# Will this change to a Trainium2 kernel pass its check?

The kernel runs 3 model parts in a row (gte, moonl, ernie) on the 8 cores of one Trainium2 chip. It is written with Tile and Bass and kept as a source tree under src/, which a build step joins into one file. The check builds it, runs it in the instruction-level simulator with the race detector on, and compares the outputs with a reference. The source before the change passes.

## The change

~~~diff
--- a/src/common/stream.py
+++ b/src/common/stream.py
@@ -1,5 +1,5 @@
 from src.common.sems import RING
-WINDOW = 4
+WINDOW = 6
 def load(name, dst, src):
     return (name, dst, src)
 def gate(sem, count):
@@ -23,7 +23,10 @@
 def landed(k, engine, name):
     for i in k.at[name][-RING:]:
         engine.wait_ge(k.s.ring[i % RING], 16 * (i // RING + 1))
-def rows(name, dst, src, tiles, step):
-    view = src[:, :].rearrange("(t p) n -> p t n", p=128)
-    return [load(name, dst[:, t : min(t + step, tiles)], view[:, t : min(t + step, tiles)]) for t in range(0, tiles, step)]
+def pieces(name, dst, src, tiles, cols):
+    _, t_all, n_all = dst.shape
+    return [load(name, dst[:, t : min(t + tiles, t_all), n : n + cols], src[:, t : min(t + tiles, t_all), n : n + cols])
+            for n in range(0, n_all, cols) for t in range(0, t_all, tiles)]
+def by_row(k, name):
+    return k.ins[name][:, :].rearrange("(t p) n -> p t n", p=128)
 
--- a/src/ernie/loads.py
+++ b/src/ernie/loads.py
@@ -1,20 +1,22 @@
 from concourse import bass
-from src.common.stream import load, rows
+from src.common.stream import by_row, load, pieces
 def cache(k, name, dst, source):
     half = k.pid % 2
-    src = k.ins[source][:, :, :, :].rearrange("(i c x) h (p t) d -> c x h i p (t d)", c=4, x=2, p=128)[bass.ds(k.pid // 2, 1)].squeeze(0)
-    return [load(name, dst[:, 3 * j + i].rearrange("p t d -> p (t d)"), src[bass.ds(core, 1), bass.ds(half, 1), i].squeeze(0).squeeze(0))
+    src = k.ins[source][:, :, :, :].rearrange("(i c x) h (t p) d -> c x h i p t d", c=4, x=2, p=128)[bass.ds(k.pid // 2, 1)].squeeze(0)
+    return [load(name, dst[:, 3 * j + i], src[bass.ds(core, 1), bass.ds(half, 1), i].squeeze(0).squeeze(0))
             for j, core in enumerate((half, 1 - half)) for i in range(3)]
 def keys(k):
     return cache(k, "kc", k.e.kc, "ernie_k_past")
 def values(k):
     return cache(k, "vc", k.e.vc, "ernie_v_past")
 def proj(k):
-    e, ins = k.e, k.ins
-    return rows("ewk", e.ewk, ins["ernie_w_k"], 8, 8) + rows("ewv", e.ewv, ins["ernie_w_v"], 8, 8) + rows("ewq", e.ewq, ins["ernie_w_q"], 8, 2)
+    e = k.e
+    small = pieces("ewk", e.ewk[:], by_row(k, "ernie_w_k"), 8, 128) + pieces("ewv", e.ewv[:], by_row(k, "ernie_w_v"), 8, 128)
+    return small + pieces("ewq", e.ewq[:], by_row(k, "ernie_w_q"), 8, 256)
 def out_w(k):
-    return rows("ewo", k.e.ewo, k.ins["ernie_w_o"], 8, 2)
+    return pieces("ewo", k.e.ewo[:], by_row(k, "ernie_w_o"), 8, 256)
 def mlp_w(k):
-    e, ins = k.e, k.ins
-    return rows("ewg", e.ewg, ins["ernie_w_gate"], 8, 4) + rows("ewu", e.ewu, ins["ernie_w_up"], 8, 4) + rows("ewd", e.ewd, ins["ernie_w_down"], 3, 2)
+    e = k.e
+    up = pieces("ewg", e.ewg[:], by_row(k, "ernie_w_gate"), 4, 384) + pieces("ewu", e.ewu[:], by_row(k, "ernie_w_up"), 4, 384)
+    return up + pieces("ewd", e.ewd[:], by_row(k, "ernie_w_down"), 3, 512)
 
--- a/src/gte/loads.py
+++ b/src/gte/loads.py
@@ -1,5 +1,5 @@
 from concourse import bass
-from src.common.stream import load, rows
+from src.common.stream import by_row, load, pieces
 ORDER = (1, 2, 3, 4, 0)
 def inputs(k):
     g, ins = k.g, k.ins
@@ -13,15 +13,13 @@
     return [load("xo", g.xo[0:64, :], x[:, 16:80, :].squeeze(0)), load("xo", g.xo[64:80, :], x[:, 0:16, :].squeeze(0))]
 def out_w(k):
     g, wo = k.g, k.ins["gte_w_o"][:, :].rearrange("(g x) d -> x g d", x=192)
-    out = []
-    for j in range(0, 4, 2):
-        out.append(load("gwo", g.woA[:, j : j + 2], wo[0:128, j : j + 2]))
+    out = pieces("gwo", g.woA[:], wo[0:128], 4, 384)
     out += [load("gwo", g.woB[64 * x : 64 * x + 64], wo[128:192, x::2]) for x in range(2)]
     return out
 def gate_w(k):
-    return rows("gwg", k.g.wg, k.ins["gte_w_gate"], 6, 1)
+    return pieces("gwg", k.g.wg[:], by_row(k, "gte_w_gate"), 6, 256)
 def up_w(k):
-    return rows("gwu", k.g.wu, k.ins["gte_w_up"], 6, 1)
+    return pieces("gwu", k.g.wu[:], by_row(k, "gte_w_up"), 6, 256)
 def down_w(k):
-    return rows("gwd", k.g.wd, k.ins["gte_w_down"], 12, 2)
+    return pieces("gwd", k.g.wd[:], by_row(k, "gte_w_down"), 4, 384)
 
--- a/src/moonl/loads.py
+++ b/src/moonl/loads.py
@@ -1,11 +1,10 @@
 from concourse import bass
-from src.common.stream import load, rows
+from src.common.stream import by_row, load, pieces
 def queries(k):
-    view = k.ins["moonl_w_q"][:, :].rearrange("(t p) n -> p t n", p=128)
-    return [load("mwq", k.m.wq9[:, t + 1].rearrange("p j n -> p (j n)"), view[:, t]) for t in range(8)]
+    return pieces("mwq", k.m.wq9[:, 1:9].rearrange("p t j n -> p t (j n)"), by_row(k, "moonl_w_q"), 4, 384)
 def latent(k):
     m, ins = k.m, k.ins
-    out = rows("mwkv", m.wkv, ins["moonl_w_kv"], 8, 8)
+    out = pieces("mwkv", m.wkv[:], by_row(k, "moonl_w_kv"), 8, 288)
     lift = ins["moonl_w_lift"][:, :].rearrange("(t p) (h r x) -> r p t h x", p=128, h=2, r=8)[bass.ds(k.pid, 1)]
     out += [load("mlift", m.lift[:, t], lift[:, :, t].squeeze(0)) for t in range(2)]
     for j, name in enumerate(("cos", "sin")):
@@ -13,11 +12,12 @@
     return out
 def out_w(k):
     wo = k.ins["moonl_w_o"][:, :].rearrange("(h r x) d -> h x r d", h=2, r=8)
-    return [load("mwo", k.m.mwo[64 * h : 64 * h + 64, r : r + 2], wo[h, :, r : r + 2]) for r in range(0, 8, 2) for h in range(2)]
+    return [x for pair in zip(*(pieces("mwo", k.m.mwo[64 * h : 64 * h + 64], wo[h], 8, 256) for h in range(2))) for x in pair]
 def gate_w(k):
-    return rows("mwg", k.m.mwg, k.ins["moonl_w_gate"], 8, 1)
+    return pieces("mwg", k.m.mwg[:], by_row(k, "moonl_w_gate"), 4, 352)
 def up_w(k):
-    return rows("mwu", k.m.mwu, k.ins["moonl_w_up"], 8, 1)
+    return pieces("mwu", k.m.mwu[:], by_row(k, "moonl_w_up"), 4, 352)
 def down_w(k):
-    return rows("mwd", k.m.mwd, k.ins["moonl_w_down"], 11, 1)
+    m, src = k.m, by_row(k, "moonl_w_down")
+    return pieces("mwd", m.mwd[:, 0:4], src[:, 0:4], 4, 512) + pieces("mwd", m.mwd[:, 4:11], src[:, 4:11], 7, 256)
 
--- a/src/schedule.py
+++ b/src/schedule.py
@@ -29,14 +29,14 @@
 from src.moonl import rows as m_rows
 def loads(k):
     s, gate = k.s, stream.gate
-    items = g_loads.own(k) + m_loads.queries(k)
-    items += [gate(s.nm, 3)] + g_loads.up_w(k)
-    items += [gate(s.no, 1)] + g_loads.down_w(k) + m_loads.latent(k) + m_loads.out_w(k)[:4]
-    items += [gate(s.pt, 1), gate(s.up, 4)] + m_loads.out_w(k)[4:] + m_loads.gate_w(k)
-    items += [gate(s.rq, 6), gate(s.qx, 1)] + m_loads.up_w(k)
-    items += [gate(s.nm, 5)] + e_loads.keys(k)[:2]
-    items += [gate(s.no, 5)] + m_loads.down_w(k) + e_loads.keys(k)[2:] + e_loads.values(k)[:2]
-    items += [gate(s.pt, 2)] + e_loads.proj(k) + e_loads.values(k)[2:] + e_loads.out_w(k) + e_loads.mlp_w(k)
+    items = g_loads.own(k) + g_loads.up_w(k) + m_loads.queries(k) + m_loads.latent(k)
+    items += [gate(s.nm, 3)] + g_loads.down_w(k)
+    items += [gate(s.op, 1)] + m_loads.out_w(k) + m_loads.down_w(k)[:2]
+    items += [gate(s.up, 4)] + m_loads.gate_w(k) + m_loads.up_w(k)
+    items += [gate(s.dn, 2)] + m_loads.down_w(k)[2:]
+    items += [gate(s.vp, 4)] + e_loads.keys(k) + e_loads.values(k)
+    items += [gate(s.op, 2)] + e_loads.proj(k)
+    items += [gate(s.up, 7)] + e_loads.out_w(k) + e_loads.mlp_w(k)
     return items
 def sp(k):
     nc, s = k.nc, k.s
~~~

## Review

The change reorders the load list, widens WINDOW from 4 to 6, changes piece shapes and swaps the cache layout in src/ernie/loads.py. What do the lines of src/common/stream.py do with WINDOW, RING, gates and landed counts?

~~~text
$ cat -n src/common/stream.py | sed -n '1,40p'
1	from src.common.sems import RING
2	WINDOW = 4
3	def load(name, dst, src):
4	    return (name, dst, src)
5	def gate(sem, count):
6	    return (None, sem, count)
7	def places(items):
8	    at = {}
9	    for i, (name, _, _) in enumerate(x for x in items if x[0]):
10	        at.setdefault(name, []).append(i)
11	    return at
12	def issue(k, items, i=0, window=WINDOW):
13	    sp, ring = k.nc.sync, k.s.ring
14	    for name, a, b in items:
15	        if name is None:
16	            sp.wait_ge(a, b)
17	            continue
18	        for j in (i - RING, i - window):
19	            if j >= 0 and (j == i - window or window < RING):
20	                sp.wait_ge(ring[j % RING], 16 * (j // RING + 1))
21	        sp.dma_start(a, b).then_inc(ring[i % RING], 16)
22	        i += 1
23	def landed(k, engine, name):
24	    for i in k.at[name][-RING:]:
25	        engine.wait_ge(k.s.ring[i % RING], 16 * (i // RING + 1))
26	def rows(name, dst, src, tiles, step):
27	    view = src[:, :].rearrange("(t p) n -> p t n", p=128)
28	    return [load(name, dst[:, t : min(t + step, tiles)], view[:, t : min(t + step, tiles)]) for t in range(0, tiles, step)]
~~~

The change moves gates and load groups in src/schedule.py. What order do the lines of src/schedule.py give for the load list and its gates?

~~~text
$ cat -n src/schedule.py | sed -n '1,80p'
1	from types import SimpleNamespace
2	from src.common import arena, attention, consts, params, sems, stream
3	from src.common import exchange, warm
4	from src.common.exchange import FIRST_GOT, SENT
5	from src.ernie import attn as e_attn
6	from src.ernie import keys as e_keys
7	from src.ernie import loads as e_loads
8	from src.ernie import mlp as e_mlp
9	from src.ernie import oproj as e_oproj
10	from src.ernie import plan as e_plan
11	from src.ernie import qkv as e_qkv
12	from src.gte import attn as g_attn
13	from src.gte import loads as g_loads
14	from src.gte import mlp as g_mlp
15	from src.gte import oproj as g_oproj
16	from src.gte import plan as g_plan
17	from src.gte import qkv as g_qkv
18	from src.gte import rows as g_rows
19	from src.gte import turn as g_turn
20	from src.moonl import attn as m_attn
21	from src.moonl import inp as m_inp
22	from src.moonl import lift as m_lift
23	from src.moonl import loads as m_loads
24	from src.moonl import mlp as m_mlp
25	from src.moonl import oproj as m_oproj
26	from src.moonl import plan as m_plan
27	from src.moonl import proj as m_proj
28	from src.moonl import reorder as m_reorder
29	from src.moonl import rows as m_rows
30	def loads(k):
31	    s, gate = k.s, stream.gate
32	    items = g_loads.own(k) + m_loads.queries(k)
33	    items += [gate(s.nm, 3)] + g_loads.up_w(k)
34	    items += [gate(s.no, 1)] + g_loads.down_w(k) + m_loads.latent(k) + m_loads.out_w(k)[:4]
35	    items += [gate(s.pt, 1), gate(s.up, 4)] + m_loads.out_w(k)[4:] + m_loads.gate_w(k)
36	    items += [gate(s.rq, 6), gate(s.qx, 1)] + m_loads.up_w(k)
37	    items += [gate(s.nm, 5)] + e_loads.keys(k)[:2]
38	    items += [gate(s.no, 5)] + m_loads.down_w(k) + e_loads.keys(k)[2:] + e_loads.values(k)[:2]
39	    items += [gate(s.pt, 2)] + e_loads.proj(k) + e_loads.values(k)[2:] + e_loads.out_w(k) + e_loads.mlp_w(k)
40	    return items
41	def sp(k):
42	    nc, s = k.nc, k.s
43	    first = g_loads.inputs(k) + g_loads.out_w(k) + g_loads.gate_w(k)
44	    stream.issue(k, first, window=sems.RING)
45	    k.pid = nc.sync.partition_id()
46	    rest = loads(k)
47	    k.at = stream.places(first + rest)
48	    stream.issue(k, rest, len(first))
49	    for arrived, n, done in ((s.l0, 2, s.done0), (s.l1, 4, s.done1)):
50	        nc.sync.wait_ge(s.rw, n)
51	        nc.sync.wait_ge(arrived, FIRST_GOT)
52	        nc.sync.nop().then_inc(done, 1)
53	def pool(k):
54	    nc, s = k.nc, k.s
55	    consts.pool(k)
56	    g_qkv.pool_zeros(k)
57	    consts.pool_loads(k)
58	    g_turn.pool(k)
59	    g_qkv.pool(k)
60	    exchange.hello(k)
61	    attention.pool(k, k.ga)
62	    g_attn.pool(k)
63	    g_oproj.pool(k)
64	    for t in range(8):
65	        m_reorder.pool(k, t)
66	    m_inp.pool(k)
67	    g_mlp.pool(k)
68	    m_proj.pool(k)
69	    m_lift.pool(k)
70	    g_rows.pool(k)
71	    attention.pool(k, k.ma)
72	    e_mlp.clear(k)
73	    m_attn.pool(k)
74	    m_oproj.pool(k)
75	    m_mlp.pool(k)
76	    m_rows.pool(k)
77	    e_oproj.pool(k)
78	    e_mlp.pool(k)
79	    nc.gpsimd.wait_ge(s.sent, 18 * SENT)
80	def pe(k):
~~~

The lines showed a ring wait at distance window and RING, landed waiting only for the last RING pieces, and an import of src/common/arena.py. Where do its lines place tiles?

~~~text
$ cat -n src/common/arena.py | sed -n '1,27p'
1	from types import SimpleNamespace
2	from src.common.isa import BF, F32, P
3	KB = 1024
4	CONST, CONST_END = 16 * KB, 21 * KB
5	LAND, LAND_END = 21 * KB, 58 * KB
6	ACTS, ACTS_END = 58 * KB, 97 * KB
7	W0, W1, W2, W3, END = 97 * KB, 142 * KB, 154 * KB, 186 * KB, 223 * KB + 512
8	BANK = 512
9	def place(nc, plan):
10	    return SimpleNamespace(**{n: nc.alloc_sbuf_tensor_at(n, list(shape), dtype, offset=off) for n, (off, shape, dtype) in plan.items()})
11	def stack(start, end, *items):
12	    plan, at = {}, start
13	    for name, shape, dtype in items:
14	        size = 4 if dtype == F32 else 2
15	        for n in shape[1:]:
16	            size *= n
17	        plan[name] = (at, shape, dtype)
18	        at += (size + 31) // 32 * 32
19	    assert at <= end, (items[0][0], at, end)
20	    return plan
21	class Banks:
22	    def __init__(self, nc):
23	        self.all = nc.alloc_psum_tensor("banks", [P, 8 * BANK], F32)
24	    def f32(self, bank, cols, rows=(0, P), at=0):
25	        return self.all[rows[0]:rows[1], bank * BANK + at : bank * BANK + at + cols]
26	    def bf(self, bank, cols, rows=(0, P), at=0):
27	        return self.all[rows[0]:rows[1], bank * BANK + at // 2 : bank * BANK + (at + cols) // 2].bitcast(BF)
~~~

src/schedule.py imports src/moonl/plan.py. Which tiles and offsets do its lines set?

~~~text
$ cat -n src/moonl/plan.py | sed -n '1,23p'
1	from src.common.arena import ACTS, ACTS_END, END, KB, LAND, LAND_END, W0, W1, W2, W3, stack
2	from src.common.isa import BF, F32, P
3	KEEP = stack(LAND + 16 * KB, LAND_END, ("land1", (64, 8, 1024), BF), ("latA", (P, 8, 2, 64), BF), ("krA", (96, 8, 64), BF), ("qA", (96, 8, 128), BF))
4	MLP = stack(W0, W1, ("mwg", (P, 8, 1408), BF), ("mwu", (P, 8, 1408), BF))
5	OUT = stack(W1, W3, ("mwo", (P, 8, 1024), BF), ("mwd", (P, 11, 1024), BF))
6	IN = stack(W3, END, ("wq9", (P, 9, 12, 128), BF), ("wkv", (P, 8, 288), BF), ("lift", (P, 2, 2, 128), BF), ("tab", (64, 2, 16), BF), ("tab8", (64, 2, 8, 16), BF))
7	BASE = ACTS + 1920 + 960 + 1536
8	ATT = stack(
9	    BASE, ACTS_END,
10	    ("msq", (P, 6, 64), BF), ("mxg", (P, 8, 64), F32), ("mrs", (P, 64), F32), ("h", (P, 8, 64), BF), ("csT", (P, 2, 64), BF), ("qn", (P, 8, 64), BF), ("qr", (P, 2, 2, 64), BF),
11	    ("mt", (P, 4, 2, 64), F32), ("kt", (64, 4, 16), F32), ("ss", (64, 1), F32), ("junk", (64, 256), BF), ("lat", (64, 256), BF), ("kr", (64, 32), BF), ("latT", (P, 2, 64), BF),
12	    ("krT", (96, 64), BF), ("latP", (P, 2, 512), BF), ("mq", (96, 2, 512), BF), ("mk", (96, 2, 512), BF), ("mv", (P, 4, 2, 65), BF), ("mpT", (P, 2, 4, 512), BF),
13	    ("mdiag", (P, 8, 128), BF), ("mmx", (P, 8), F32), ("mrc", (P, 2, 4), F32), ("mix", (P, 4, 128), BF),
14	)
15	ACT = stack(
16	    BASE, ACTS_END,
17	    ("mixR", (64, 8, 128), BF), ("x2", (P, 8, 64), F32), ("xg2", (P, 8, 64), F32), ("rs2", (P, 64), F32), ("h2", (P, 2, 8, 64), BF),
18	    ("mact", (P, 2, 512), F32), ("mhid", (P, 11, 128), BF), ("mpart", (P, 512), BF), ("mrecv", (P, 512), BF), ("y1T", (P, 8, 64), BF),
19	)
20	LATE = {**stack(ACT["xg2"][0], ACT["rs2"][0], ("mu", (P, 512), F32)), **stack(ACT["mact"][0], ACT["mhid"][0], ("mrows", (64, 1024), BF)),
21	        **stack(ACT["mpart"][0], ACT["y1T"][0], ("sq2", (P, 8, 64), BF), ("mixT", (P, 8, 64), BF))}
22	ACT_END = ACT["y1T"][0] + 1024
23	PLAN = {**KEEP, **MLP, **OUT, **IN, **ATT, **ACT, **LATE}
~~~

src/schedule.py also imports src/ernie/plan.py. Which tiles and offsets do its lines set?

~~~text
$ cat -n src/ernie/plan.py | sed -n '1,19p'
1	from src.common.arena import ACTS_END, END, KB, W0, W1, W3, stack
2	from src.common.isa import BF, F32, P
3	from src.moonl import plan as moonl
4	LATER = moonl.KEEP["latA"][0]
5	KEEP = {**stack(LATER, LATER + 2 * KB, ("h2R", (24, 1024), BF)), **stack(LATER + 2 * KB, LATER + 5 * KB, ("parts", (P, 8, 192), BF)), **stack(LATER + 5 * KB, LATER + 6 * KB, ("x2A", (P, 8, 24), F32))}
6	CACHE = stack(W3, END, ("kc", (P, 6, 11, 128), BF), ("vc", (P, 6, 11, 128), BF))
7	TURNED = stack(moonl.ACT_END, ACTS_END, ("kT", (P, 66, 128), BF))
8	PROJ = {**stack(W1, W1 + 16 * KB, ("ewq", (P, 8, 1024), BF)), **stack(W1 + 38 * KB, W3, ("ewk", (P, 8, 128), BF), ("ewv", (P, 8, 128), BF))}
9	MLP = stack(W0, W1, ("ewo", (P, 8, 1024), BF), ("ewg", (P, 8, 384), BF), ("ewu", (P, 8, 384), BF), ("ewd", (P, 3, 1024), BF))
10	PARTNER = stack(moonl.BASE, moonl.ACT["x2"][0], ("x6", (P, 2, 8, 3), BF), ("xoR", (P, 8, 3), F32))
11	ACTS = stack(
12	    moonl.ACT["x2"][0], moonl.ACT["mact"][0],
13	    ("esq", (P, 2, 8, 3), BF), ("exg", (P, 2, 8, 3), F32), ("ers", (P, 6), F32), ("eh6", (P, 2, 8, 3), BF), ("qk", (P, 10, 6), F32), ("et", (P, 9, 6), F32), ("eq6", (P, 9, 6), BF),
14	    ("m1", (P, 48), F32), ("m2", (P, 48), F32), ("m3", (48, 1), F32), ("dg", (48, 48), BF), ("pT", (P, 11, 48), BF), ("pn", (P, 48), F32), ("pvn", (P, 48), F32), ("tot", (P, 48), F32),
15	    ("emix", (P, 48), BF), ("xoS", (P, 8, 3), F32), ("ex2", (P, 8, 3), F32), ("esq2", (P, 8, 3), BF), ("exg2", (P, 8, 3), F32), ("ers2", (P, 3), F32), ("eh2", (P, 8, 3), BF), ("h2A", (P, 8, 24), BF),
16	    ("eact", (P, 72), F32), ("ehid", (P, 3, 24), BF), ("epart", (P, 192), BF), ("yT", (P, 8, 24), BF),
17	)
18	ROWS = {**stack(moonl.ACT["mhid"][0], moonl.ACT["mpart"][0], ("erows", (24, 1024), BF)), **stack(moonl.ACT["mact"][0] + 2 * KB, moonl.ACT["mhid"][0], ("hrow", (3, 1024), BF))}
19	PLAN = {**KEEP, **CACHE, **TURNED, **PROJ, **MLP, **PARTNER, **ACTS, **ROWS}
~~~

The new gates use s.nm, s.op, s.up, s.dn and s.vp. Which lines of src/ name these semaphores, as increments or waits?

~~~text
$ grep -rnE '\bs\.(nm|op|up|dn|vp|no)\b' src
src/gte/mlp.py:12:    pe.wait_ge(s.no, 1)
src/gte/mlp.py:31:    act.wait_ge(s.dn, 1)
src/gte/mlp.py:39:    dve.wait_ge(s.no, 2)
src/gte/mlp.py:43:    dve.wait_ge(s.dn, 2)
src/gte/attn.py:44:    k.nc.gpsimd.wait_ge(k.s.nm, 3)
src/gte/rows.py:4:    pe.wait_ge(s.no, 3)
src/gte/qkv.py:41:        last.then_inc(s.vp, 1)
src/gte/qkv.py:52:        act.wait_ge(s.vp, i + 1)
src/gte/oproj.py:28:    last.then_inc(s.op, 1)
src/gte/oproj.py:41:    dve.wait_ge(s.op, 1)
src/gte/oproj.py:47:    k.nc.gpsimd.wait_ge(s.no, 1)
src/ernie/qkv.py:21:    pe.wait_ge(s.no, 6)
src/ernie/qkv.py:37:    dve.tensor_tensor(e.eh6[:], e.exg[:], spread(e.ers[:].rearrange("p (s n) -> p s n", s=2), 2, 8), op=ALU.mult).then_inc(s.no, 1)
src/ernie/oproj.py:21:    pe.wait_ge(s.no, 7)
src/ernie/oproj.py:48:    dve.tensor_tensor(e.eh2[:], e.exg2[:], spread(e.ers2[:], 1, 8), op=ALU.mult).then_inc(s.no, 1)
src/moonl/proj.py:10:    pe.wait_ge(s.no, 4)
src/moonl/mlp.py:8:    pe.wait_ge(s.no, 5)
src/moonl/mlp.py:27:    act.wait_ge(s.dn, 3)
src/moonl/mlp.py:41:    dve.wait_ge(s.dn, 4)
src/moonl/attn.py:45:    k.nc.gpsimd.wait_ge(k.s.nm, 5)
src/moonl/lift.py:22:    last.then_inc(s.vp, 1)
src/moonl/lift.py:37:    dve.wait_ge(s.vp, 4)
src/moonl/inp.py:11:    k.nc.scalar.wait_ge(k.s.no, 3)
src/moonl/inp.py:25:    dve.wait_ge(s.no, 3)
src/moonl/oproj.py:14:    pe.wait_ge(s.nm, 5)
src/moonl/oproj.py:25:    last.then_inc(s.op, 1)
src/moonl/oproj.py:37:    dve.wait_ge(s.op, 2)
src/moonl/oproj.py:44:    k.nc.gpsimd.wait_ge(k.s.no, 5)
src/schedule.py:33:    items += [gate(s.nm, 3)] + g_loads.up_w(k)
src/schedule.py:34:    items += [gate(s.no, 1)] + g_loads.down_w(k) + m_loads.latent(k) + m_loads.out_w(k)[:4]
src/schedule.py:35:    items += [gate(s.pt, 1), gate(s.up, 4)] + m_loads.out_w(k)[4:] + m_loads.gate_w(k)
src/schedule.py:37:    items += [gate(s.nm, 5)] + e_loads.keys(k)[:2]
src/schedule.py:38:    items += [gate(s.no, 5)] + m_loads.down_w(k) + e_loads.keys(k)[2:] + e_loads.values(k)[:2]
src/common/mlp.py:7:    for w, bank, sem in ((wg, g % 2, s.gt), (wu, 2 + g % 2, s.up)):
src/common/mlp.py:24:    dve.wait_ge(s.up, g0 + g + 1)
src/common/mlp.py:38:    last.then_inc(s.dn, 1)
src/common/attention.py:10:            pe.wait_ge(s.nm, a.h0 + h - 1)
src/common/attention.py:59:        dve.tensor_tensor(out, mixed, cast(recip, mixed.shape[-1]), op=ALU.mult).then_inc(s.nm, 1)
src/common/norms.py:47:        dve.tensor_tensor(out, c, cast(bias, toks), op=ALU.add).then_inc(s.no, 1)
src/common/norms.py:61:    dve.tensor_tensor(out, xg, spread(rs, 1, xg.shape[1]), op=ALU.mult).then_inc(s.no, 1)
~~~

The gate s.vp 4 frees W3 to END, where lift, tab and wq9 lie. What do the lines of src/moonl/lift.py read before and after vp reaches 4?

~~~text
$ cat -n src/moonl/lift.py | sed -n '1,45p'
1	from src.common import warm
2	from src.common.exchange import GOT
3	from src.common.stream import landed
4	def blocks(ap):
5	    return ap.rearrange("p (b r i) -> p b r i", b=4, r=8)
6	def from_cores(ap):
7	    return ap.rearrange("p r (b i) -> p b r i", b=4)
8	def pe(k):
9	    pe, m, s = k.nc.tensor, k.m, k.s
10	    warm.keep(k, 6, 1)
11	    landed(k, pe, "mlift")
12	    pe.wait_ge(s.lp, 2)
13	    for h in range(2):
14	        for t in range(2):
15	            last = pe.matmul(k.bank.f32(h, 512, rows=(0, 64)), m.lift[:, t, h, 0:64], m.latP[:, t, :], start=t == 0, stop=t == 1)
16	        last.then_inc(s.kn, 1)
17	    pe.wait_ge(s.qx, 1)
18	    for b in range(4):
19	        for t in range(2):
20	            last = pe.matmul(k.bank.f32(2, 512)[:, 128 * b : 128 * b + 128].rearrange("p (h e) -> p h e", h=2), m.latP[:, t, b * 128 : b * 128 + 128],
21	                             m.lift[:, t, :, 64:128], start=t == 0, stop=t == 1)
22	    last.then_inc(s.vp, 1)
23	def act(k):
24	    act, m, s = k.nc.scalar, k.m, k.s
25	    for h in range(2):
26	        act.wait_ge(s.kn, h + 1)
27	        act.copy(m.mk[0:64, h, :], k.bank.f32(h, 512, rows=(0, 64))).then_inc(s.ke, 1)
28	def dve(k):
29	    dve, m, s = k.nc.vector, k.m, k.s
30	    dve.wait_ge(s.xl, GOT)
31	    for t in range(2):
32	        dve.tensor_copy(blocks(m.latP[:, t]), from_cores(m.latA[:, :, t])).then_inc(s.lp, 1)
33	    dve.wait_ge(s.xn, GOT)
34	    dve.wait_ge(s.xr, GOT)
35	    for h in range(2):
36	        dve.tensor_copy(blocks(m.mq[:, h]), from_cores(m.qA[:, :, 64 * h : 64 * h + 64])).then_inc(s.qo, 1)
37	    dve.wait_ge(s.vp, 4)
38	    dve.tensor_copy(m.mv[:, :, :, 0:64], k.bank.f32(2, 512).rearrange("p (b h e) -> p b h e", b=4, h=2)).then_inc(s.vv, 1)
39	def pool(k):
40	    pool, m, s = k.nc.gpsimd, k.m, k.s
41	    pool.memset(m.mv[:, :, :, 64:65], 1.0).then_inc(s.ones, 1)
42	    pool.wait_ge(s.ones, 3)
43	    pool.wait_ge(s.xk, GOT)
44	    for h in range(2):
45	        pool.tensor_copy(blocks(m.mk[64:96, h]), from_cores(m.krA[64:96])).then_inc(s.ko, 1)
~~~

Do the lines of src/ernie/attn.py treat any cache slot, p or t, by its position, as the layout swap in cache would disturb?

~~~text
$ cat -n src/ernie/attn.py | sed -n '1,67p'
1	from src.common.isa import ACT, ALU, AX, spread
2	from src.common.stream import landed
3	from src.ernie.config import COLS, NK, SCALE, SEQ, SPLIT
4	PARTS = ((3, 0, SPLIT), (4, SPLIT, NK - SPLIT))
5	def bank(k, part):
6	    b, _, n = PARTS[part]
7	    return k.bank.f32(b, COLS * n).rearrange("p (t c) -> p t c", c=COLS)
8	def pe(k):
9	    pe, e, s = k.nc.tensor, k.e, k.s
10	    pe.wait_ge(s.er, 3)
11	    pe.wait_ge(s.kev_d, 5)
12	    pe.wait_ge(s.kev_a, 4)
13	    new = k.bank.f32(5, COLS)
14	    for j in range(SEQ):
15	        q = e.eq6[:, 0:8, j]
16	        pe.matmul(new[:, 8 * j : 8 * j + 8], e.eq6[:, 8, j : j + 1].to_broadcast([128, 128]), q, start=j == 0, stop=j == SEQ - 1)
17	    for part, (_, first, n) in enumerate(PARTS):
18	        for t in range(n):
19	            for j in range(SEQ):
20	                last = pe.matmul(bank(k, part)[:, t, 8 * j : 8 * j + 8], e.kT[:, 11 * j + first + t, :], e.eq6[:, 0:8, j], start=t == 0 and j == 0, stop=t == n - 1 and j == SEQ - 1)
21	        last.then_inc(s.es, 1)
22	    pe.wait_ge(s.em, 4)
23	    pe.transpose(k.bank.f32(6, 128, rows=(0, COLS)), e.m1[:], k.c.id_f[:]).then_inc(s.emp, 1)
24	    pe.wait_ge(s.em, 6)
25	    for part, (_, _, n) in enumerate(PARTS):
26	        pe.matmul(bank(k, part), k.c.ones[:COLS, :], spread(e.dg[:], 1, n), start=False, stop=True, skip_group_check=True).then_inc(s.emp, 1)
27	    pe.matmul(new, k.c.ones[:COLS, :], e.dg[:], start=False, stop=True, skip_group_check=True).then_inc(s.emp, 1)
28	    landed(k, pe, "vc")
29	    pe.wait_ge(s.ew, 2)
30	    for t in range(NK):
31	        last = pe.matmul(k.bank.f32(0, COLS), k.c.ones[:], e.pT[:, t, :], start=t == 0, stop=t == NK - 1)
32	    last.then_inc(s.ev, 1)
33	    for j in range(SEQ):
34	        for t in range(NK):
35	            last = pe.matmul(k.bank.f32(1, COLS)[:, 8 * j : 8 * j + 8], e.vc[:, j, t, :], e.pT[:, t, 8 * j : 8 * j + 8], start=t == 0, stop=t == NK - 1)
36	    last.then_inc(s.ev, 1)
37	def act(k):
38	    act, e, s = k.nc.scalar, k.e, k.s
39	    for part, (_, first, n) in enumerate(PARTS):
40	        act.wait_ge(s.emp, 2 + part)
41	        act.activation(e.pT[:, first : first + n, :], bank(k, part), ACT.Exp, scale=SCALE).then_inc(s.ew, 1)
42	    act.wait_ge(s.emp, 4)
43	    act.activation(e.pn[:], k.bank.f32(5, COLS), ACT.Exp, scale=SCALE).then_inc(s.ew, 1)
44	def dve(k):
45	    dve, e, s = k.nc.vector, k.e, k.s
46	    for part, dst in enumerate((e.m1, e.m2)):
47	        dve.wait_ge(s.es, part + 1)
48	        dve.tensor_reduce(dst[:], bank(k, part).rearrange("p t c -> p c t"), axis=AX.X, op=ALU.max).then_inc(s.em, 1)
49	    dve.wait_ge(s.em, 1)
50	    dve.tensor_tensor(e.m1[:], e.m1[:], k.bank.f32(5, COLS), op=ALU.max).then_inc(s.em, 1)
51	    dve.wait_ge(s.em, 3)
52	    dve.tensor_tensor(e.m1[:], e.m1[:], e.m2[:], op=ALU.max).then_inc(s.em, 1)
53	    dve.wait_ge(s.emp, 1)
54	    dve.tensor_reduce(e.m3[:], k.bank.f32(6, 128, rows=(0, COLS)), axis=AX.X, op=ALU.max).then_inc(s.em, 1)
55	    dve.wait_ge(s.em, 5)
56	    dve.tensor_scalar(e.dg[:], k.c.id[:COLS, :COLS], e.m3[:], -1.0, op0=ALU.mult, op1=ALU.mult).then_inc(s.em, 1)
57	    groups = lambda ap: ap.rearrange("p (j g) -> p j g", g=8)
58	    dve.wait_ge(s.ew, 3)
59	    dve.tensor_tensor(groups(e.pvn[:]), groups(e.pn[:]), spread(e.qk[:, 9, :], 2, 8), op=ALU.mult).then_inc(s.en, 1)
60	    dve.wait_ge(s.ev, 1)
61	    dve.tensor_tensor(e.tot[:], k.bank.f32(0, COLS), e.pn[:], op=ALU.add).then_inc(s.en, 1)
62	    dve.wait_ge(s.en, 2)
63	    dve.reciprocal(e.tot[:], e.tot[:]).then_inc(s.en, 1)
64	    dve.wait_ge(s.ev, 2)
65	    dve.tensor_tensor(e.pvn[:], k.bank.f32(1, COLS), e.pvn[:], op=ALU.add).then_inc(s.en, 1)
66	    dve.wait_ge(s.en, 4)
67	    dve.tensor_tensor(e.emix[:], e.pvn[:], e.tot[:], op=ALU.mult).then_inc(s.en, 1)
~~~

kT is built from kc in src/ernie/keys.py. Which slots of kc do its lines turn, and which waits stand before them?

~~~text
$ cat -n src/ernie/keys.py | sed -n '1,22p'
1	from src.common.exchange import SENT
2	from src.common.stream import landed
3	GROUPS = [list(range(g, min(g + 8, 66))) for g in range(0, 66, 8)]
4	def bank(k, g):
5	    return k.bank.bf(6 + g % 2, 128 * len(GROUPS[g]))
6	def pe(k, g):
7	    pe, e, s = k.nc.tensor, k.e, k.s
8	    if g == 0:
9	        landed(k, pe, "kc")
10	    if g >= 2:
11	        pe.wait_ge(s.kev_a if g % 2 else s.kev_d, g // 2)
12	    for x, n in enumerate(GROUPS[g]):
13	        last = pe.transpose(bank(k, g)[:, 128 * x : 128 * x + 128], e.kc[:, n // 11, n % 11, :], k.c.id[:])
14	    last.then_inc(s.kp, 1)
15	def take(k, g):
16	    s = k.s
17	    engine, copy, sem = (k.nc.scalar, k.nc.scalar.copy, s.kev_a) if g % 2 else (k.nc.vector, k.nc.vector.tensor_copy, s.kev_d)
18	    if g < 2:
19	        engine.wait_ge(s.sent, 11 * SENT)
20	    engine.wait_ge(s.kp, g + 1)
21	    first = GROUPS[g][0]
22	    copy(k.e.kT[:, first : first + len(GROUPS[g])].rearrange("p t n -> p (t n)"), bank(k, g)).then_inc(sem, 1)
~~~

The projection in src/moonl/proj.py reads tiles that lie under the later cache. On which engines do its lines read them, and what precedes vp 4?

~~~text
$ cat -n src/moonl/proj.py | sed -n '1,76p'
1	from src.common import exchange
2	from src.common.consts import col
3	from src.common.exchange import SENT
4	from src.common.isa import ACT, ALU, cast, spread
5	from src.common.rope import rotate
6	from src.common.stream import landed
7	def pe(k):
8	    pe, m, s = k.nc.tensor, k.m, k.s
9	    landed(k, pe, "mwkv")
10	    pe.wait_ge(s.no, 4)
11	    for bank, cols in ((1, slice(0, 256)), (4, slice(256, 288))):
12	        ps = k.bank.f32(bank, cols.stop - cols.start, rows=(0, 64))
13	        for t in range(8):
14	            last = pe.matmul(ps, m.h[:, t, :], m.wkv[:, t, cols], start=t == 0, stop=t == 7)
15	        last.then_inc(s.lt, 1)
16	    pe.wait_ge(s.rod, 8)
17	    pe.wait_ge(s.rop, 16)
18	    pr = k.bank.f32(3, 256).rearrange("p (j n) -> p j n", j=4)
19	    pn = k.bank.f32(2, 512).rearrange("p (j n) -> p j n", j=8)
20	    def tile(out, j):
21	        for t in range(8):
22	            last = pe.matmul(out, m.wq9[:, t, j, :], m.h[:, t, :], start=t == 0, stop=t == 7)
23	        return last
24	    for j in range(4):
25	        last = tile(pr[:, j, :], 8 + j)
26	    last.then_inc(s.qk, 1)
27	    for j in range(2):
28	        tile(pn[:, j, :], j)
29	    pe.wait_ge(s.rk, 6)
30	    pe.wait_ge(s.mtc, 1)
31	    pe.transpose(k.bank.bf(5, 64, rows=(64, 96)), m.kr[:], k.c.id[:64, :64]).then_inc(s.ltt, 1)
32	    pe.wait_ge(s.la, 4)
33	    for t in range(2):
34	        last = pe.transpose(k.bank.bf(6, 128)[:, 64 * t : 64 * t + 64], m.lat[:, t * 128 : t * 128 + 128], k.c.id[:64, :64])
35	    last.then_inc(s.ltt, 1)
36	    for j in range(2, 8):
37	        last = tile(pn[:, j, :], j)
38	    last.then_inc(s.qk, 1)
39	def act(k):
40	    act, m, s = k.nc.scalar, k.m, k.s
41	    act.wait_ge(s.lt, 1)
42	    act.activation(m.junk[:], k.bank.f32(1, 256, rows=(0, 64)), ACT.Square, accum_out=m.ss[:]).then_inc(s.la, 1)
43	    act.wait_ge(s.la, 1)
44	    act.activation(m.ss[:], m.ss[:], ACT.Ln, bias=k.c.eps[0:64, 1:2], scale=1.0 / 256).then_inc(s.la, 1)
45	    act.wait_ge(s.la, 2)
46	    act.activation(m.ss[:], m.ss[:], ACT.Exp, scale=-0.5).then_inc(s.la, 1)
47	    act.wait_ge(s.ltt, 1)
48	    act.copy(m.krT[64:96, :], k.bank.bf(5, 64, rows=(64, 96))).then_inc(s.lx, 1)
49	    act.wait_ge(s.qk, 8)
50	    act.copy(m.qn[:].rearrange("p j n -> p (j n)"), k.bank.f32(2, 512)).then_inc(s.qx, 1)
51	def dve(k):
52	    dve, m, s = k.nc.vector, k.m, k.s
53	    dve.wait_ge(s.lt, 2)
54	    pk = k.bank.f32(4, 32, rows=(0, 64))
55	    rotate(dve, s.rk, 0, (m.kr[:, 0:16], m.kr[:, 16:32]), pk[:, 0:16], pk[:, 16:32], m.tab[:, 0, :], m.tab[:, 1, :], [m.kt[:, j] for j in range(4)])
56	    dve.wait_ge(s.la, 3)
57	    dve.tensor_scalar(m.lat[:], k.bank.f32(1, 256, rows=(0, 64)), m.ss[:], None, op0=ALU.mult).then_inc(s.la, 1)
58	    dve.wait_ge(s.ltt, 2)
59	    pl = k.bank.bf(6, 128).rearrange("p (t n) -> p t n", t=2)
60	    dve.tensor_tensor(m.latT[:], pl, cast(col(k, "moonl_g_c"), 64), op=ALU.mult).then_inc(s.lz, 1)
61	    dve.wait_ge(s.qk, 7)
62	    dve.wait_ge(s.mtc, 1)
63	    halves = k.bank.f32(3, 256).rearrange("p (h x n) -> p h x n", h=2, x=2)
64	    cos, sin = (spread(m.csT[:, j], 1, 2) for j in range(2))
65	    rotate(dve, s.rq, 0, (m.qr[:, 0], m.qr[:, 1]), halves[:, :, 0], halves[:, :, 1], cos, sin, [m.mt[:, j] for j in range(4)])
66	def pool(k):
67	    pool, m, s = k.nc.gpsimd, k.m, k.s
68	    pool.wait_ge(s.sent, 4 * SENT)
69	    pool.wait_ge(s.lx, 1)
70	    exchange.to_all(k, m.krA[64:96], m.krT[64:96, :], s.xk, "repeat", "R p f -> S p R f")
71	    pool.wait_ge(s.lz, 1)
72	    exchange.to_all(k, m.latA[:].rearrange("p r t n -> p r (t n)"), m.latT[:].rearrange("p t n -> p (t n)"), s.xl, "repeat", "R p f -> S p R f")
73	    pool.wait_ge(s.qx, 1)
74	    exchange.to_all(k, m.qA[0:64], m.qn[:], s.xn, "rearrange", "R (h d) S n -> S d R (h n)", h=2)
75	    pool.wait_ge(s.rq, 6)
76	    exchange.to_all(k, m.qA[64:96], m.qr[:].rearrange("p x h n -> p x (h n)"), s.xr, "rearrange", "R (S d) x c -> S (x d) R c", d=16)
~~~

The gate s.op 2 now frees mwo for ewq. Is the increment to 2 after the last mwo read in src/moonl/oproj.py?

~~~text
$ cat -n src/moonl/oproj.py | sed -n '1,45p'
1	from src.common import exchange, warm
2	from src.common.consts import col
3	from src.common.exchange import GOT
4	from src.common.isa import ALU, cast
5	from src.common.norms import rms_act, rms_dve, rms_pe
6	from src.common.stream import landed
7	from src.moonl.inp import x
8	def out(k):
9	    return k.bank.f32(0, 512).rearrange("p (t n) -> p t n", t=8)
10	def pe(k):
11	    pe, m, s = k.nc.tensor, k.m, k.s
12	    landed(k, pe, "mwo")
13	    pe.wait_ge(s.dg, 16)
14	    pe.wait_ge(s.nm, 5)
15	    warm.keep(k, 6, 5)
16	    pe.wait_ge(s.xm, GOT)
17	    for r in range(8):
18	        last = pe.transpose(k.bank.bf(6, 512)[:, 64 * r : 64 * r + 64], m.mixR[:, r, :], k.c.id[:64, :64])
19	    last.then_inc(s.mtd, 1)
20	    warm.keep(k, 2, 5)
21	    pe.wait_ge(s.mtd, 4)
22	    for j in range(8):
23	        for r in range(8):
24	            last = pe.matmul(out(k)[:, j, :], m.mwo[:, r, j * 128 : j * 128 + 128], m.mixT[:, r, :], start=r == 0, stop=r == 7)
25	    last.then_inc(s.op, 1)
26	    warm.keep(k, 4, 5)
27	    rms_pe(k, 2, 1, m.sq2[:], k.bank.f32(1, 64), range(8))
28	    warm.keep(k, 9, 5)
29	def act(k):
30	    m = k.m
31	    k.nc.scalar.wait_ge(k.s.mtd, 3)
32	    k.nc.scalar.copy(m.mixT[:].rearrange("p r n -> p (r n)"), k.bank.bf(6, 512)).then_inc(k.s.mtd, 1)
33	    k.nc.scalar.wait_ge(k.s.rx, 2)
34	    rms_act(k, 2, 1, m.x2[:], m.sq2[:], m.rs2[:], k.bank.f32(1, 64), 8, k.c.eps[:, 1:2])
35	def dve(k):
36	    dve, m, s = k.nc.vector, k.m, k.s
37	    dve.wait_ge(s.op, 2)
38	    for first, last in ((0, 5), (6, 7)):
39	        dve.tensor_tensor(m.x2[:, first : last + 1], out(k)[:, first : last + 1], x(k, first, last), op=ALU.add).then_inc(s.rx, 1)
40	    dve.wait_ge(s.rx, 2)
41	    dve.tensor_tensor(m.xg2[:], m.x2[:], cast(col(k, "moonl_g_m"), 64), op=ALU.mult).then_inc(s.ng, 1)
42	    rms_dve(k, 2, 1, m.xg2[:], m.rs2[:], m.h2[:, 0])
43	def pool(k):
44	    k.nc.gpsimd.wait_ge(k.s.no, 5)
45	    exchange.to_partner(k, k.m.h2[:, 1], k.m.h2[:, 0], k.s.xx2)
~~~

The lines showed no cache slot treated by position: scores, maxima, sums and products run over all 11 tiles. On which engines do the lines of src/moonl/inp.py read tab and tab8?

~~~text
$ cat -n src/moonl/inp.py | sed -n '1,34p'
1	from src.common import warm
2	from src.common.consts import col
3	from src.common.isa import ALU, cast, spread
4	from src.common.norms import rms_act, rms_dve, rms_pe
5	from src.common.stream import landed
6	TILES = [0, 1, 2, 3, 4, 5, 0, 1]
7	def x(k, first, last):
8	    return k.g.y0T[:, TILES[first] : TILES[last] + 1, 0:64]
9	def act(k):
10	    m = k.m
11	    k.nc.scalar.wait_ge(k.s.no, 3)
12	    rms_act(k, 2, 0, x(k, 0, 5), m.msq[:], m.mrs[:], k.bank.f32(0, 64), 8, k.c.eps[:, 1:2])
13	def pe(k):
14	    pe, m, s = k.nc.tensor, k.m, k.s
15	    pe.wait_ge(s.mt8, 1)
16	    pt = k.bank.bf(5, 128)
17	    for j in range(2):
18	        last = pe.transpose(pt[:, 64 * j : 64 * j + 64], m.tab8[:, j].rearrange("p r d -> p (r d)"), k.c.id[:64, :64])
19	    last.then_inc(s.mtp, 1)
20	    rms_pe(k, 2, 0, m.msq[:], k.bank.f32(0, 64), TILES)
21	    warm.keep(k, 5, 7)
22	def dve(k):
23	    dve, m, s = k.nc.vector, k.m, k.s
24	    gain = col(k, "moonl_g_a")
25	    dve.wait_ge(s.no, 3)
26	    dve.tensor_tensor(m.mxg[:, 0:6], x(k, 0, 5), cast(gain[:, 0:6], 64), op=ALU.mult)
27	    dve.tensor_tensor(m.mxg[:, 6:8], x(k, 6, 7), cast(gain[:, 6:8], 64), op=ALU.mult).then_inc(s.ng, 1)
28	    dve.wait_ge(s.mtp, 1)
29	    dve.tensor_copy(m.csT[:].rearrange("p j n -> p (j n)"), k.bank.bf(5, 128)).then_inc(s.mtc, 1)
30	    rms_dve(k, 2, 0, m.mxg[:], m.mrs[:], m.h[:])
31	def pool(k):
32	    pool, m, s = k.nc.gpsimd, k.m, k.s
33	    landed(k, pool, "mtab")
34	    pool.tensor_copy(m.tab8[:], spread(m.tab[:], 2, 8)).then_inc(s.mt8, 1)
~~~

The lines showed that tab is read by pool and vector code, tab8 by PE, and that vp reaches 4 after the lift.

## Verdict

1. The change reorders loads, moves gates, widens WINDOW to 6, reshapes pieces and swaps the cache to (t p).
2. kc and vc replace wq9, wkv, lift and tab after vp 4. The lift gives the fourth; PE earlier waited for rod 8, rop 16, mt8 and rk 6. Closed.
3. ewq waits for op 2 (after mwo); ewk starts at 180, where mwd ends. Closed.
4. Ring: j = i-12 and i-6 are both awaited, so counts stay ordered. The producers of vp 4 and op 2 need only loads issued earlier: no cycle there.
5. The cache swap weighs most. Keys and values permute alike; max, sum and product cover 11 tiles without mask. A DMA shape or descriptor limit stays open, unlikely.

Forecast: passes.

## The check

~~~text
tile_stack_gte_moonl_ernie.py: 43 modules, 1675 lines
Relative error of output 0 in the simulator: 3.661e-03
Relative error of output 1 in the simulator: 6.452e-03
Relative error of output 2 in the simulator: 8.163e-03
1 passed
~~~

## What the pass rests on

The check passed, with errors of 3.661e-03, 6.452e-03 and 8.163e-03, so the moved gates held in this run. Do the docs say whether RaceCondition is found by order of waits or by simulated time?

~~~text
$ grep -rnE 'RaceCondition|race detector|happens-before|potentially conflicting' docs
(library or docs, not printed)
~~~

Of the moved gates, s.vp 4 stands before the cache that is stacked from W3 on. Where does it stand in the load list of the changed src/schedule.py?

~~~text
$ cat -n src/schedule.py | sed -n '30,42p'
30	def loads(k):
31	    s, gate = k.s, stream.gate
32	    items = g_loads.own(k) + g_loads.up_w(k) + m_loads.queries(k) + m_loads.latent(k)
33	    items += [gate(s.nm, 3)] + g_loads.down_w(k)
34	    items += [gate(s.op, 1)] + m_loads.out_w(k) + m_loads.down_w(k)[:2]
35	    items += [gate(s.up, 4)] + m_loads.gate_w(k) + m_loads.up_w(k)
36	    items += [gate(s.dn, 2)] + m_loads.down_w(k)[2:]
37	    items += [gate(s.vp, 4)] + e_loads.keys(k) + e_loads.values(k)
38	    items += [gate(s.op, 2)] + e_loads.proj(k)
39	    items += [gate(s.up, 7)] + e_loads.out_w(k) + e_loads.mlp_w(k)
40	    return items
41	def sp(k):
42	    nc, s = k.nc, k.s
~~~

src/schedule.py line 37 holds gate(s.vp, 4) directly before keys and values. The docs grep did not settle order against time. What does the check report when that gate alone is gone?

The wait for vp 4 guards the tiles under the cache. kc starts at 186 KB and vc follows it; wq9, wkv, lift and tab lie in that space. PE raises vp the fourth time after its last lift matmul. Without the wait, the last gate before the cache is dn 2, raised before m_proj.pe and m_lift.pe start, and no later ring wait depends on them. The cache writes are then unordered with the reads of wq9 and lift, so the race detector should name them; if the bytes also arrive early, a conflicting read could come first.

~~~diff
--- a/src/schedule.py
+++ b/src/schedule.py
@@ -34,7 +34,7 @@
     items += [gate(s.op, 1)] + m_loads.out_w(k) + m_loads.down_w(k)[:2]
     items += [gate(s.up, 4)] + m_loads.gate_w(k) + m_loads.up_w(k)
     items += [gate(s.dn, 2)] + m_loads.down_w(k)[2:]
-    items += [gate(s.vp, 4)] + e_loads.keys(k) + e_loads.values(k)
+    items += e_loads.keys(k) + e_loads.values(k)
     items += [gate(s.op, 2)] + e_loads.proj(k)
     items += [gate(s.up, 7)] + e_loads.out_w(k) + e_loads.mlp_w(k)
     return items
~~~

The build should succeed and the check should fail, likely with a data race, RaceCondition, between a sync-queue write of kc or vc and a PE read of wq9 or lift.

~~~text
tile_stack_gte_moonl_ernie.py: 43 modules, 1675 lines
E   concourse.bass_interp.WorkerRaceCondition: Worker process crashed during simulation: 1 (exit code 1), 2 (exit code 1), 3 (exit code 1), 4 (exit code 1), 5 (exit code 1), 6 (exit code 1), 7 (exit code 1), 8 (exit code 1)
E   Worker 1 raised bass_rust.RaceCondition: Single-core race (core 0)
E   WRITE(timed_kernel/vc_214) without proper synchronization with prior op READ(timed_kernel/wq9_167) which is Pool instruction #58, but this WRITE is only synchronized with Pool instructions through #57. The current op is SDMA packets on HWDGE queue of SP (qSPDynamicHW) engines 0,1,2,3,4,5,6,7,8,9,10,11,12,13,14,15 (#84 on engine 0).
E   Prior Instruction I-912 :  PL TensorCopy wait:S[rop]>=10 out=[dt.bfloat16@timed_kernel/wq9_167_set+8704:[[13824, 128], [1, 256]]] in=[dt.bfloat16@timed_kernel/wq9_167_set+9280:[[13824, 128], [16, 2], [96, 8], [1, 16]]]  update:S[rop]++1 layer=timed_kernel
E   Current Instruction I-492 :  SP DMACopy wait:S[ring6]>=112 out=[dt.bfloat16@timed_kernel/vc_214_set:[[8448, 128], [128, 11], [1, 128]], R64[SP_bcreg0_lo:SP_bcreg0_hi]] in=[dt.bfloat16@ernie_v_past_set:R[SP_tmp_6849][[128, 128], [16384, 11], [1, 128]], R64[SP_bcreg0_lo:SP_bcreg0_hi]] queue=qSPDynamicHW mode=Copy oob_is_err=True cce_op=AluOpType.bypass single_packet=False ant_dge_precooked=True  update:S[ring0]+=16 layer=timed_kernel
E   Prior READ AP: PhysicalAccessPattern(ap=[[13824, 128], [16, 2], [96, 8], [1, 16]], offset=9280, dtype=dt.bfloat16, dynamic_ap_info=None, memref='timed_kernel/wq9_167', memsetref='timed_kernel/wq9_167_set', shape_register=None, bass_ap=None)
E   Current WRITE AP: PhysicalAccessPattern(ap=[[8448, 128], [128, 11], [1, 128]], offset=0, dtype=dt.bfloat16, dynamic_ap_info=None, memref='timed_kernel/vc_214', memsetref='timed_kernel/vc_214_set', shape_register=None, bass_ap=None)
E   Shadow view of prior READ:880
E   Shadow view of current WRITE:1026
E   Prior Instruction Traceback:
E     File "test_sim_stack_gte_moonl_ernie.py", line 1161, in test_tile_stack_gte_moonl_ernie
E       _rtest()
E     File "test_sim_stack_gte_moonl_ernie.py", line 867, in test_tile_stack_gte_moonl_ernie
E       _ret = tile_stack_gte_moonl_ernie_kernel(tc, ins, outs)
E     File "src/main.py:6, in tile_stack_gte_moonl_ernie_kernel
E       schedule__run(tc, ins, outs)
E     File "src/schedule.py:155, in schedule__run
E       program(k)
E     File "src/schedule.py:65, in schedule__pool
E       moonl_reorder__pool(k, t)
E     File "src/moonl/reorder.py:22, in moonl_reorder__pool
E       pool.tensor_copy(out, moonl_reorder__source(k, t)[:, h, :, 64:96].rearrange("p r (x d) -> p x r d", x=2)).then_inc(s.rop, 1)
E   Current Instruction Traceback:
E     File "test_sim_stack_gte_moonl_ernie.py", line 1161, in test_tile_stack_gte_moonl_ernie
E       _rtest()
E     File "test_sim_stack_gte_moonl_ernie.py", line 867, in test_tile_stack_gte_moonl_ernie
E       _ret = tile_stack_gte_moonl_ernie_kernel(tc, ins, outs)
E     File "src/main.py:6, in tile_stack_gte_moonl_ernie_kernel
E       schedule__run(tc, ins, outs)
E     File "src/schedule.py:155, in schedule__run
E       program(k)
E     File "src/schedule.py:48, in schedule__sp
E       common_stream__issue(k, rest, len(first))
E     File "src/common/stream.py:21, in common_stream__issue
E       sp.dma_start(a, b).then_inc(ring[i % common_sems__RING], 16)
E   caused by RuntimeError: in instruction I-492: OpDebugInfo(OpDebugInfoData { op_name: None, tensorizer_id: None, filename: Some("tile_stack_gte_moonl_ernie.py"), lineno: Some(249), bass_funcname: Some("common_stream__issue"), kernel_name: Some("test_tile_stack_gte_moonl_ernie:timed_kernel"), 
E   (The other workers' errors are in this exception's `raised`, and on stderr.)
1 failed
~~~

## Why

In src/ernie/plan.py, kc and vc are stacked from W3, where src/moonl/plan.py places wq9. The changed src/schedule.py puts gate(s.vp, 4) before both cache loads. That count also covers the Pool copies that raise rop: in src/moonl/proj.py PE waits for rop 16 before raising qk, qk 8 precedes qx, and src/moonl/lift.py waits for qx before raising vp. The changed kernel passed; with that gate alone removed, RaceCondition came. The runs do not isolate the other gates, WINDOW 6 or the cache layout.

The forecast slipped on the reader: it named PE, but the reported pair was the vc write and a Pool TensorCopy reading wq9 in src/moonl/reorder.py.

Both passing versions held the cache loads behind a gate, nm 5 before and vp 4 after; without vp 4 the changed version raced.

Read before the verdict: src/common/stream.py:1-40, src/schedule.py:1-80, src/common/arena.py:1-27, src/moonl/plan.py:1-23, src/ernie/plan.py:1-19, src/moonl/lift.py:1-45, src/ernie/attn.py:1-67, src/ernie/keys.py:1-22, src/moonl/proj.py:1-76, src/moonl/oproj.py:1-45, src/moonl/inp.py:1-34.
